# Will this change to a Trainium2 kernel pass its check?

The kernel runs 3 model parts in a row (fnetl, yuan, dsdec) on the 8 cores of one Trainium2 chip. It is written with Tile and Bass and kept as a source tree under src/, which a build step joins into one file. The check builds it, runs it in the instruction-level simulator with the race detector on, and compares the outputs with a reference. The source before the change passes.

## The change

~~~diff
--- a/src/common/places.py
+++ b/src/common/places.py
@@ -1,31 +1,31 @@
 PLACES = {
-    "f_mixed": 0, "d_lat.2": 0, "d_mix": 0, "y_recvb": 0, "d_y": 0, "d_opart": 128, "f_cos_d.3": 2560, "d_yT": 4096,
-    "vec_raw": 6656, "f_cos_t": 6784, "d_ql": 8192, "d_ctx": 8192, "d_pdiag": 8576, "y_cos_rows": 8960,
-    "f_part0": 8960, "f_y": 8960, "y_mixa": 8960, "y_sta": 8960, "d_qn": 8960, "d_krrow": 8960, "d_qr": 9088,
-    "d_krT": 9088, "d_newT": 9152, "f_xT1": 9216, "y_stalla": 9216, "parts_in": 9472, "d_part": 9472, "y_tail": 9472,
-    "vec_rows": 9856, "y_cos_rest": 10368, "f_x.3": 10496, "y_twice": 10496, "y_hsend": 11008, "y_n": 11648,
-    "f_x.1": 12544, "y_rows": 13568, "y_rsend": 13696, "f_xT0": 14592, "d_turn": 15232, "d_rope_vec": 15488,
-    "y_wu.3": 15616, "d_x4": 15616, "d_h4": 17152, "d_hid": 17920, "f_w_up.1": 21120, "f_part1": 21120,
-    "y_wd.1": 21120, "f_n": 25216, "d_wuv": 25216, "y_partb": 25216, "f_hid": 26240, "f_x.0": 27264, "f_cen": 27264,
-    "y_mallb": 27264, "d_wo.1": 27264, "f_sin_d.3": 29312, "d_latT.1": 31360, "d_pT": 31360, "f_b_b": 33408,
-    "d_wu.3": 34688, "y_wq.1": 35456, "y_mixb": 35456, "y_h2a": 35456, "y_stb": 35456, "y_ptb": 36480, "y_pa": 36480,
-    "y_sqb": 37248, "y_pta": 38528, "y_sqa": 38528, "f_recv1": 39552, "d_qrecv": 39552, "d_krraw": 40128,
-    "y_xallb": 40192, "d_pall": 40192, "d_rope_rows": 44800, "f_turned": 45056, "f_res": 46656, "y_sin_rest": 48064,
-    "y_wu.0": 48384, "d_new": 53888, "d_wd.3": 53888, "f_sin_t": 54912, "y_res": 54912, "d_h": 54912, "d_p": 54912,
-    "d_qsend": 56192, "d_rope": 56768, "d_qrp": 57024, "d_pnew": 57216, "d_which": 57408, "y_rot": 57472,
-    "y_mask": 57728, "y_wu.2": 57984, "f_cos_d.1": 63488, "y_stallb": 63488, "y_wd.4": 64512, "f_sin_d.2": 67584,
-    "d_lat.0": 68608, "d_wd.0": 68608, "f_cos_d.0": 71680, "d_wd.1": 72704, "f_g_b": 76800, "y_xalla": 76800,
-    "onesf": 78848, "y_wv.1": 79360, "y_xb": 79360, "d_sq": 80384, "d_gc": 81152, "y_xa": 82176, "d_x": 82432,
-    "ones": 83456, "y_wv.0": 83712, "y_hid": 83712, "d_wd.4": 87552, "f_sin_d.1": 87808, "d_lat.1": 87808,
-    "d_wd.5": 91648, "f_x.4": 91904, "f_x.2": 93952, "y_sin_rows": 96000, "d_ctxall": 96000, "y_wg.0": 96384,
-    "f_all1": 101888, "y_q": 101888, "d_latT.0": 101888, "d_wu.0": 101888, "y_v": 103168, "y_k": 104704,
-    "f_all0": 107008, "d_wd.2": 107392, "y_malla": 110080, "d_latT.2": 110080, "d_wu.2": 111488, "y_hall": 112128,
-    "f_cos_d.2": 117248, "y_cos": 117248, "d_rotn": 118272, "d_wg.2": 118272, "y_wk.1": 121344, "d_wkv": 121344,
-    "d_rotT": 123776, "d_wu.1": 123776, "y_wo.0": 125440, "f_w_up.0": 129536, "y_wd.2": 129920, "y_wu.1": 134016,
-    "y_resin": 139520, "d_wq.1": 139520, "d_wg.0": 139520, "y_wk.0": 140800, "y_sin": 144896, "f_w_down.0": 145536,
-    "y_wd.3": 145664, "y_wg.1": 149760, "ident": 155264, "y_wg.3": 155520, "f_w_down.1": 161024, "y_wd.5": 161024,
-    "vec": 165120, "power": 165312, "vec_blocks": 165376, "y_wg.2": 165568, "y_wo.1": 171072, "d_wo.0": 171072,
-    "f_sin_d.0": 175168, "y_wd.0": 175168, "f_recv0": 179264, "y_h": 179264, "d_wukT": 179264, "d_wg.1": 179264,
-    "d_wq.0": 181312, "y_wq.0": 184512, "d_wg.3": 184768, "f_own": 188608, "d_wuk": 188608,
+    "d_rope": 0, "d_pdiag": 0, "d_mix": 0, "d_h4": 0, "d_part": 0, "y_rot": 256, "d_gc": 256, "vec_raw": 512,
+    "y_cos": 512, "d_x4": 768, "d_rope_vec": 1152, "y_wg.3": 1280, "d_hid": 2304, "y_tail": 2304, "d_y": 2304,
+    "y_rows": 6400, "d_yT": 6400, "f_all0": 6784, "y_hsend": 6784, "y_sta": 6784, "d_sq": 6784, "y_mixa": 7040,
+    "y_sqa": 7296, "d_wuv": 7552, "y_rsend": 9600, "y_wd.3": 9600, "f_cen": 10880, "f_w_up.1": 11904, "y_q": 13696,
+    "y_hid": 13696, "f_y": 14976, "f_sin_d.2": 16000, "f_hid": 16000, "y_res": 17536, "d_h": 17536, "d_wg.2": 17536,
+    "d_qn": 18304, "d_krraw": 18304, "d_krrow": 18368, "d_qr": 18432, "d_wuk": 18816, "y_pa": 18816, "y_stb": 19584,
+    "f_x.3": 20096, "y_pta": 20864, "d_wukT": 20864, "y_sin": 21120, "y_sin_rows": 22144, "d_rope_rows": 22400,
+    "y_mask": 22656, "y_cos_rest": 22912, "y_cos_rows": 23040, "y_xa": 23040, "y_wg.2": 23296, "ident": 28800,
+    "y_wu.1": 29056, "ones": 34560, "f_all1": 34816, "y_n": 34816, "y_mallb": 34816, "d_wo.1": 34816,
+    "y_partb": 34816, "f_part0": 36864, "d_wo.0": 38912, "f_x.4": 39936, "y_twice": 39936, "f_sin_t": 41984,
+    "d_lat.0": 43008, "f_cos_d.1": 43264, "d_wd.1": 44288, "f_mixed": 47360, "y_recvb": 48384, "f_cos_t": 49920,
+    "f_w_up.0": 51200, "y_xallb": 51200, "f_w_down.0": 55296, "d_pall": 57856, "y_wg.0": 59392, "f_cos_d.2": 64896,
+    "y_wd.0": 64896, "y_hall": 68992, "d_wq.1": 68992, "d_wg.0": 68992, "f_xT1": 74112, "d_newT": 74496,
+    "d_opart": 74496, "d_krT": 74560, "y_sin_rest": 74752, "d_turn": 74880, "d_qsend": 75136, "d_ctx": 75264,
+    "vec": 75712, "f_x.0": 75904, "y_stallb": 75904, "y_xb": 76928, "onesf": 77952, "f_w_down.1": 78464, "d_x": 78464,
+    "y_wd.2": 79232, "f_xT0": 82560, "power": 83328, "y_wk.0": 83392, "y_wd.4": 83392, "f_g_b": 87488,
+    "y_wd.1": 87488, "f_res": 89536, "vec_rows": 90944, "d_ctxall": 91584, "y_wu.2": 91968, "f_sin_d.3": 97472,
+    "f_part1": 97472, "parts_in": 97472, "f_x.1": 101568, "d_ql": 103616, "y_stalla": 104384, "y_wg.1": 104640,
+    "d_which": 110144, "y_wu.3": 110208, "y_wu.0": 115712, "f_cos_d.3": 121216, "d_lat.2": 121216, "d_wd.3": 121216,
+    "f_cos_d.0": 125312, "d_wd.0": 125312, "d_pnew": 129408, "f_x.2": 129600, "y_xalla": 129600, "y_wv.1": 131648,
+    "y_ptb": 131648, "y_h2a": 131648, "y_sqb": 131648, "d_rotT": 131648, "d_wu.1": 131648, "y_mixb": 133696,
+    "f_own": 135744, "y_v": 135744, "vec_blocks": 137792, "y_wq.1": 137984, "y_wd.5": 137984, "y_wo.1": 142080,
+    "d_latT.2": 142080, "d_wu.2": 142080, "y_wq.0": 146176, "d_pT": 147584, "d_wd.2": 147584, "d_qrp": 150272,
+    "d_new": 150464, "f_sin_d.1": 151488, "d_lat.1": 151488, "d_wd.5": 151680, "f_n": 155584, "f_sin_d.0": 157632,
+    "d_rotn": 159680, "d_wg.1": 159680, "f_recv1": 162752, "y_h": 162752, "d_wkv": 162752, "d_latT.1": 165184,
+    "d_wu.0": 165184, "y_wo.0": 168000, "d_wu.3": 170688, "f_recv0": 172096, "y_k": 172096, "d_latT.0": 173376,
+    "d_wd.4": 176192, "y_wk.1": 177344, "y_resin": 181440, "d_wq.0": 181568, "d_wg.3": 181568, "y_wv.0": 182720,
+    "f_turned": 186816, "d_qrecv": 187712, "y_malla": 188288, "d_p": 188288, "f_b_b": 188416,
 }
 
--- a/src/common/stream.py
+++ b/src/common/stream.py
@@ -9,10 +9,17 @@
         self.ring = [tc.alloc_semaphore(f"stream_{i}") for i in range(RING)]
     def add(self, name, src, dst=None, clear=None):
         self.queue.append(Load(name, src, dst, clear))
+    def mark(self, name):
+        self.queue.append(name)
     def advance(self, stage):
-        now = -1 if stage is None else self.arena.plan.stages[stage]
-        while self.queue and self.arena.plan.free_after(self.queue[0].name) <= now:
+        self.now = -1 if stage is None else self.arena.plan.stages[stage]
+        while self.queue and not isinstance(self.queue[0], str) and self.arena.plan.free_after(self.queue[0].name) <= self.now:
             self.issue(self.queue.pop(0))
+    def gate(self, name, ap, stage):
+        assert self.queue[0] == name, self.queue[0]
+        self.queue.pop(0)
+        self.nc.sync.keepalive_nop([self.nc.sync.lower_ap(ap)])
+        self.advance(stage)
     def issue(self, load):
         tile = self.arena[load.name]
         sem = self.ring[self.issued % RING]
--- a/src/dsdec/plan.py
+++ b/src/dsdec/plan.py
@@ -25,7 +25,7 @@
     p.add("d_wkv", (P, KT * KVC + P - KVC), "y_attn", "d_q")
     p.add("d_gc", (B, C), "y_attn", "d_kv")
     p.add("d_wo", (P, HEADS, D), "d_in", "d_mix", parts=2)
-    p.add("d_wg", (P, KT, HIDC), "d_kv", "d_gu", parts=4)
+    p.add("d_wg", (P, KT, HIDC), ("d_kv", "d_kv", "d_attn", "d_attn"), "d_gu", parts=4)
     p.add("d_wu", (P, KT, HIDC), "d_ctx", "d_gu", parts=4)
     p.add("d_wd", (P, 6, D), "d_mix", "d_down", parts=6)
     p.add("d_rope", (P, P), "start", "d_kv")
@@ -37,7 +37,7 @@
     p.add("d_h", (P, KT, T), "d_in", "d_kv")
     p.add("d_qn", (P, HEADS, T), "d_q", "d_q")
     p.add("d_qr", (P, T), "d_q", "d_q")
-    p.add("d_qsend", (P, 8, SEND), "start", "d_q")
+    p.add("d_qsend", (P, 8, SEND), "start", "d_attn")
     p.add("d_qrecv", (P, 8, SEND), "y_qkv", "d_attn")
     p.add("d_krrow", (B, ROT), "d_kv", "d_kv")
     p.add("d_newT", (P, CT, B), "d_kv", "d_attn")
@@ -51,14 +51,14 @@
     p.add("d_pdiag", (ROWS, ROWS), "d_ctx", "d_ctx")
     p.add("d_pnew", (P, ROWS), "start", "d_ctx")
     p.add("d_which", (ROWS, B), "start", "d_ctx")
-    p.add("d_ctx", (P, 8, CT * B, 2), "d_ctx", "d_ctx")
+    p.add("d_ctx", (P, 8, CT * B, 2), "d_ctx", "d_gu")
     p.add("d_ctxall", (P, 8, CT * B, 2), "y_qkv", "d_mix")
     p.add("d_mix", (P, HEADS, T), "d_mix", "d_mix")
-    p.add("d_opart", (P, KT, T), "d_mix", "d_mix")
+    p.add("d_opart", (P, KT, T), "d_mix", "d_down")
     p.add("d_x4", (P, KT, T), "d_gu", "d_out", F32)
     p.add("d_h4", (P, KT, T), "d_gu", "d_gu")
     p.add("d_hid", (P, 6, T), "d_gu", "d_down")
-    p.add("d_part", (P, KT, T), "d_down", "d_down")
+    p.add("d_part", (P, KT, T), "d_down", "d_out")
     p.add("d_pall", (P, 8, KT, T), "d_gu", "d_out")
     p.add("d_yT", (P, KT, T), "d_out", "d_out")
     p.add("d_y", (T, D), "d_out", "d_out")
--- a/src/fnetl/plan.py
+++ b/src/fnetl/plan.py
@@ -23,13 +23,13 @@
     p.add("f_n", (ROWS, D), "f_dft", "f_dft")
     p.add("f_res", (P, DT * ROWS + PAD), "start", "f_out")
     for c in range(CHUNKS):
-        p.add(f"f_xT{c}", (P, KC, ROWS), "f_dft", "f_up")
+        p.add(f"f_xT{c}", (P, KC, ROWS), "f_dft", "f_down")
         p.add(f"f_all{c}", (P, 8, KC, ROWS), "f_dft", "f_up")
-        p.add(f"f_part{c}", (P, 8, KC, ROWS), "f_down", "f_down")
+        p.add(f"f_part{c}", (P, 8, KC, ROWS), "f_down", "f_out")
         p.add(f"f_recv{c}", (P, 8 * KC * ROWS + PAD), "start", "f_out")
     p.add("f_hid", (P, HT, T), "f_up", "f_down")
     p.add("f_cen", (ROWS, D), "f_out", "f_out", F32)
-    p.add("f_y", (ROWS, D), "f_out", "f_out")
+    p.add("f_y", (ROWS, D), "f_out", "y_attn")
 def loads(s, ins):
     s.add("f_cos_t", ins["fnetl_cos_t"][:, :])
     s.add("f_sin_t", ins["fnetl_sin_t"][:, :])
@@ -38,13 +38,13 @@
         for name, key in (("f_cos_d", "fnetl_cos_d"), ("f_sin_d", "fnetl_sin_d")):
             s.add(f"{name}.{i}", ins[key].rearrange("(p k) d -> p k d", p=P)[:, 2 * i : 2 * i + 2, :])
     in_parts(s, ins, "f_w_up", "fnetl_w_m0up", DT, 2)
-    in_parts(s, ins, "f_w_down", "fnetl_w_m0down", HT, 2)
 def in_parts(s, ins, name, key, tiles, parts):
     src = ins[key].rearrange("(p k) n -> p k n", p=P)
     per = tiles // parts
     for i in range(parts):
         s.add(f"{name}.{i}", src[:, per * i : per * (i + 1), :])
-def rows(s, ins):
+def late_loads(s, ins):
+    in_parts(s, ins, "f_w_down", "fnetl_w_m0down", HT, 2)
     s.add("f_g_b", ins["fnetl_g_b0"].rearrange("(o d) -> o d", o=1).to_broadcast([ROWS, D]))
     s.add("f_b_b", ins["fnetl_b_b0"].rearrange("(o d) -> o d", o=1).to_broadcast([ROWS, D]))
 
--- a/src/schedule.py
+++ b/src/schedule.py
@@ -26,6 +26,11 @@
     dplan.buffers(p)
     p.place()
     return p
+def gated_waits(s, ex, first, mark, ap, stage):
+    def last():
+        ex.wait(first + CHUNKS - 1)
+        s.gate(mark, ap, stage)
+    return [lambda c=c: ex.wait(first + c) for c in range(CHUNKS - 1)] + [last]
 def fnetl(tc, a, s, pool, ins, y0):
     nc = tc.nc
     outs_of = [a[f"f_all{c}"][:] for c in range(CHUNKS)] + [fmlp.received(a, c) for c in range(CHUNKS)]
@@ -45,7 +50,7 @@
         tables.masks(tc, a)
         dtables.build(tc, a)
         tables.ropes(tc, a)
-        fmlp.up(tc, a, [lambda c=c: ex.wait(c) for c in range(CHUNKS)])
+        fmlp.up(tc, a, gated_waits(s, ex, 0, "x1", a[f"f_all{CHUNKS - 1}"][:], "f_dft"))
         s.advance("f_up")
         for c in range(CHUNKS):
             fmlp.down(tc, a, c)
@@ -54,7 +59,7 @@
         s.advance("f_down")
         for k in range(8):
             qkv.fold(tc, a, "y_wq", k)
-        ffinish.run(tc, a, pool, [lambda c=c: ex.wait(CHUNKS + c) for c in range(CHUNKS)])
+        ffinish.run(tc, a, pool, gated_waits(s, ex, CHUNKS, "parts", fmlp.received(a, CHUNKS - 1), "f_down"))
         enter.scaled(tc, a, pool)
         ex.send(4, a["y_hall"][:], a["y_hsend"][:], GATHER, "R p k t -> S p R k t")
         enter.residual(tc, a)
@@ -65,7 +70,7 @@
         ex.send(6, y0[:, :], a["f_y"][:], GATHER, "R p d -> S (R p) d")
         for i in (4, 5, 6):
             ex.wait(i)
-    s.advance("f_out")
+    s.gate("y0", a["y_hall"][:], "f_out")
 def mlp_pieces(tc, a, ex, pool):
     def project():
         ex.wait(2)
@@ -159,18 +164,26 @@
     s.advance("b_rows")
     ex.wait(2)
     output.final(tc, a, outs[2])
+def load_order(s, ins):
+    fplan.loads(s, ins)
+    s.mark("x1")
+    fplan.late_loads(s, ins)
+    yplan.loads(s, ins)
+    yplan.attention_weights(s, ins)
+    yplan.gate_weights(s, ins)
+    s.mark("parts")
+    yplan.up_weights(s, ins)
+    s.mark("y0")
+    yplan.down_weights(s, ins)
+    dplan.cache_loads(s, ins)
+    dplan.weights(s, ins)
 def program(tc, ins, outs):
     nc = tc.nc
     with tc.tile_pool(name="arena", bufs=1) as sbuf, tc.tile_pool(name="banks", bufs=8, space=bass.MemoryType.PSUM) as psum, tc.tile_pool(name="small", bufs=2) as small, tc.tile_pool(name="work", bufs=1) as work:
         pool = Scratch(small, work)
         a = Arena(tc, make_plan(), sbuf, psum)
         s = Stream(tc, a)
-        fplan.loads(s, ins)
-        fplan.rows(s, ins)
-        yplan.loads(s, ins)
-        yplan.weights(s, ins)
-        dplan.cache_loads(s, ins)
-        dplan.weights(s, ins)
+        load_order(s, ins)
         y0 = nc.dram_tensor("y0_all", [640, 1024], BF16)
         y1 = nc.dram_tensor("y1_all", [8, 128, 3, 256], BF16)[:, :, :, :]
         with tc.manual_schedule(engines=ENGINES):
--- a/src/yuan/plan.py
+++ b/src/yuan/plan.py
@@ -16,7 +16,7 @@
     p.add("y_wo", (P, KT, 256), "start", "y_down", parts=2)
     p.add("y_wg", (P, KT, HIDC), "start", "d_mix", parts=4)
     p.add("y_wu", (P, KT, HIDC), "start", "d_mix", parts=4)
-    p.add("y_wd", (P, 6, D), "f_out", "d_down", parts=6)
+    p.add("y_wd", (P, 6, D), ("y_qkv",) * 3 + ("y_attn",) * 3, "d_down", parts=6)
     for n in ("y_cos", "y_sin"):
         p.add(f"{n}_rows", (P, 2, 64), "start", "f_up")
         p.add(f"{n}_rest", (64, 64), "start", "f_up")
@@ -25,8 +25,8 @@
     p.add("y_rot", (P, P), "start", "y_qkv")
     p.add("y_mask", (P, P), "start", "y_o")
     p.add("y_n", (80, 1024), "f_out", "f_out")
-    p.add("y_hsend", (P, 8, TOK), "f_out", "f_out")
-    p.add("y_rsend", (P, 4, 2, 2, TOK), "f_out", "f_out")
+    p.add("y_hsend", (P, 8, TOK), "f_out", "y_qkv")
+    p.add("y_rsend", (P, 4, 2, 2, TOK), "f_out", "y_qkv")
     p.add("y_hall", (P, 8, 8, TOK), "f_dft", "y_qkv")
     p.add("y_resin", (P, 8, 2, TOK), "f_dft", "y_qkv")
     p.add("y_res", (P, 2, T), "y_qkv", "y_down")
@@ -36,13 +36,13 @@
     p.add("y_v", (P, 3, HEADS * P), "y_qkv", "y_o")
     p.add("y_pta", (P, 3, P), "y_attn", "y_attn")
     p.add("y_ptb", (P, HEADS, 2, 256), "y_attn", "y_o")
-    p.add("y_mixa", (P, HEADS, 64), "y_attn", "y_attn")
-    p.add("y_mixb", (P, HEADS, 256), "y_attn", "y_o")
+    p.add("y_mixa", (P, HEADS, 64), "y_attn", "y_gu")
+    p.add("y_mixb", (P, HEADS, 256), "y_attn", "y_down")
     for g, n in (("a", 64), ("b", 256)):
         stage = {"a": "y_o", "b": "y_down"}[g]
         p.add(f"y_x{g}", (P, 2, n), stage, "b_rows")
         p.add(f"y_sq{g}", (P, 2, n), stage, stage)
-        p.add(f"y_st{g}", (1, n), stage, stage, F32)
+        p.add(f"y_st{g}", (1, n), stage, {"a": "y_down", "b": "d_kv"}[g], F32)
     p.add("y_h2a", (P, 8, 2, 64), "y_gu", "y_gu")
     p.add("y_malla", (P, 8, HEADS, 64), "y_qkv", "y_down")
     p.add("y_mallb", (P, 8, HEADS, 256), "y_qkv", "y_down")
@@ -53,15 +53,15 @@
     p.add("parts_in", (P, 8, KT, NEXT), "y_qkv", "d_gu")
     p.add("y_recvb", (P, 8, 2, BULK), "d_gu", "b_rows")
     p.add("y_hid", (P, 6, T), "y_gu", "d_down")
-    p.add("y_pa", (P, KT, NEXT), "y_down", "y_down")
-    p.add("y_partb", (P, 8, 2, BULK), "d_gu", "b_rows")
+    p.add("y_pa", (P, KT, NEXT), "y_down", "d_q")
+    p.add("y_partb", (P, 8, 2, BULK), "d_gu", "d_out")
     p.add("y_rows", (P, 3, 256), "b_rows", "b_rows")
     p.add("y_tail", (NEXT, D), "b_rows", "b_rows")
 def loads(s, ins):
     for name, key in (("y_cos", "yuan_cos"), ("y_sin", "yuan_sin")):
         s.add(f"{name}_rows", ins[key][:256, :].rearrange("(t p) e -> p t e", p=P))
         s.add(f"{name}_rest", ins[key][256:, :])
-def weights(s, ins):
+def attention_weights(s, ins):
     for w in "qkv":
         src = ins[f"yuan_w_{w}"].rearrange("(h p k) n -> p h k n", h=2, p=P)
         for h in range(2):
@@ -69,7 +69,10 @@
     src = ins["yuan_w_o"].rearrange("(k p) n -> p k n", p=P)
     for h in range(2):
         s.add(f"y_wo.{h}", src[:, 8 * h : 8 * h + 8])
+def gate_weights(s, ins):
     by_block(s, ins, "y_wg", "yuan_w_gate", 2)
+def up_weights(s, ins):
     by_block(s, ins, "y_wu", "yuan_w_up", 2)
+def down_weights(s, ins):
     by_rows(s, ins, "y_wd", "yuan_w_down", 6)
 
~~~

## Review

The diff moves loads behind marks, adds Stream.gate, and gives most tiles a new place in places.py. Starting from its src/schedule.py hunks: in which order do exchanges, waits, advances and loads stand in fnetl, and what do the gated waits replace?

~~~text
$ cat -n src/schedule.py | sed -n '1,80p'
1	from concourse import bass
2	from src.common import consts
3	from src.common.arena import Arena, Plan, Scratch
4	from src.common.base import BF16, ENGINES
5	from src.common.exchange import exchange
6	from src.common.ordering import Filler
7	from src.common.softmax import normalized
8	from src.common.stream import Stream
9	from src.dsdec import attend as dattend, cache, newkey, output, query, tables as dtables
10	from src.dsdec import plan as dplan
11	from src.dsdec.config import ROWS, SCALE
12	from src.fnetl import dft, finish as ffinish, mlp as fmlp
13	from src.fnetl import plan as fplan
14	from src.fnetl.config import CHUNKS
15	from src.yuan import attend, enter, finish as yfinish, mlp as ymlp, oproj, qkv, tables
16	from src.yuan import plan as yplan
17	from src.yuan.mlp import SLOTS
18	STAGES = ("start", "f_dft", "f_up", "f_down", "f_out", "y_qkv", "y_attn", "y_o", "y_gu", "y_down",
19	          "d_in", "d_q", "d_kv", "d_attn", "d_ctx", "d_mix", "d_gu", "d_down", "b_rows", "d_out", "end")
20	GATHER, TO_EACH = "repeat", "rearrange"
21	def make_plan():
22	    p = Plan(STAGES)
23	    consts.plan(p, "start", "end")
24	    fplan.buffers(p)
25	    yplan.buffers(p)
26	    dplan.buffers(p)
27	    p.place()
28	    return p
29	def fnetl(tc, a, s, pool, ins, y0):
30	    nc = tc.nc
31	    outs_of = [a[f"f_all{c}"][:] for c in range(CHUNKS)] + [fmlp.received(a, c) for c in range(CHUNKS)]
32	    outs_of += [a["y_hall"][:], a["y_resin"][:], y0[:, :]]
33	    with exchange(tc, outs_of, len(outs_of)) as ex:
34	        dft.turn_tables(nc, a)
35	        dft.mix_positions(nc, a)
36	        halves = dft.mix_features(nc, a)
37	        consts.widen(tc, a)
38	        dft.norm(nc, a, pool, halves)
39	        for c in range(CHUNKS):
40	            dft.turn_norm(nc, a, c)
41	            ex.send(c, a[f"f_all{c}"][:], a[f"f_xT{c}"][:], GATHER, "R p k t -> S p R k t")
42	        dft.residual(nc, a)
43	        s.advance("f_dft")
44	        consts.turn_blocks(tc, a)
45	        tables.masks(tc, a)
46	        dtables.build(tc, a)
47	        tables.ropes(tc, a)
48	        fmlp.up(tc, a, [lambda c=c: ex.wait(c) for c in range(CHUNKS)])
49	        s.advance("f_up")
50	        for c in range(CHUNKS):
51	            fmlp.down(tc, a, c)
52	            flat = a[f"f_part{c}"][:].rearrange("p s k t -> p s (k t)")
53	            ex.send(CHUNKS + c, fmlp.received(a, c), flat, TO_EACH, "R p S x -> S p R x")
54	        s.advance("f_down")
55	        for k in range(8):
56	            qkv.fold(tc, a, "y_wq", k)
57	        ffinish.run(tc, a, pool, [lambda c=c: ex.wait(CHUNKS + c) for c in range(CHUNKS)])
58	        enter.scaled(tc, a, pool)
59	        ex.send(4, a["y_hall"][:], a["y_hsend"][:], GATHER, "R p k t -> S p R k t")
60	        enter.residual(tc, a)
61	        ex.send(5, a["y_resin"][:].rearrange("p r m t -> p r (m t)"), a["y_rsend"][:].rearrange("p s d m t -> p (s d) (m t)"), TO_EACH, "R p S x -> S p R x")
62	        for w in "kv":
63	            for k in range(8):
64	                qkv.fold(tc, a, f"y_w{w}", k)
65	        ex.send(6, y0[:, :], a["f_y"][:], GATHER, "R p d -> S (R p) d")
66	        for i in (4, 5, 6):
67	            ex.wait(i)
68	    s.advance("f_out")
69	def mlp_pieces(tc, a, ex, pool):
70	    def project():
71	        ex.wait(2)
72	        oproj.run(tc, a, "b")
73	        ex.send(3, a["y_xallb"][:], a["y_xb"][:], GATHER, "R p m t -> S p R m t")
74	        ex.send(4, a["y_stallb"][:], a["y_stb"][:], GATHER, "R p t -> S (R p) t")
75	    def scale():
76	        ex.wait(3)
77	        ex.wait(4)
78	        ymlp.scale_input(tc, a, pool, "b")
79	    mlp = [project, scale] + [lambda j=j: ymlp.gate_up_b(tc, a, pool, j) for j in range(6)]
80	    return Filler(mlp + [lambda r=r, m=m: ymlp.down_b(tc, a, r, m) for r, m in SLOTS])
~~~

Each exchange wait for f_all stands in fmlp.up at line 48, after tables.masks, dtables.build and tables.ropes on lines 45 to 47. The diff queues the yplan.loads entries y_cos_rows and its kin behind mark x1, popped in that wait. From the diff's Stream hunk: how are loads issued, and how does a reader wait for one?

~~~text
$ cat -n src/common/stream.py | sed -n '1,50p'
1	from src.common.base import P
2	RING = 10
3	class Load:
4	    def __init__(self, name, src, dst, clear):
5	        self.name, self.src, self.dst, self.clear = name, src, dst, clear
6	class Stream:
7	    def __init__(self, tc, arena):
8	        self.tc, self.nc, self.arena, self.queue, self.issued = tc, tc.nc, arena, [], 0
9	        self.ring = [tc.alloc_semaphore(f"stream_{i}") for i in range(RING)]
10	    def add(self, name, src, dst=None, clear=None):
11	        self.queue.append(Load(name, src, dst, clear))
12	    def advance(self, stage):
13	        now = -1 if stage is None else self.arena.plan.stages[stage]
14	        while self.queue and self.arena.plan.free_after(self.queue[0].name) <= now:
15	            self.issue(self.queue.pop(0))
16	    def issue(self, load):
17	        tile = self.arena[load.name]
18	        sem = self.ring[self.issued % RING]
19	        self.issued += 1
20	        if load.clear:
21	            self.nc.gpsimd.memset(load.clear(tile), 0.0)
22	        with self.tc.tile_critical(name=f"load_{self.issued}", done={(sem, 16): [tile]}):
23	            self.nc.sync.dma_start(out=load.dst(tile) if load.dst else tile[:], in_=load.src).then_inc(sem, 16)
24	def by_block(s, ins, name, key, step):
25	    w = ins[key].rearrange("(b p m) n -> p b m n", p=P, m=2)
26	    for i in range(8 // step):
27	        view = lambda t: t[:].rearrange("p (b m) n -> p b m n", m=2)
28	        s.add(name if step == 8 else f"{name}.{i}", w[:, i * step : (i + 1) * step], view)
29	def by_rows(s, ins, name, key, tiles):
30	    w = ins[key]
31	    rows = w.shape[0]
32	    for i in range(tiles):
33	        n = min(P, rows - P * i)
34	        clear = (lambda t, n=n: t[: P - n, :, :]) if n < P else None
35	        s.add(f"{name}.{i}", w[P * i : P * i + n, :], lambda t, n=n: t[P - n :, 0, :], clear)
~~~

Question beside that of the Stream file: the diff puts y_cos_rows, y_cos_rest, y_sin_rows and y_sin_rest behind mark x1, while line 47 of src/schedule.py calls tables.ropes ahead of line 48. Which lines of src/ read or load those four tiles?

~~~text
$ grep -rnE '_rows"|_rest"|_rows\b.*y_|y_cos|y_sin|yuan_cos' src
src/schedule.py:19:          "d_in", "d_q", "d_kv", "d_attn", "d_ctx", "d_mix", "d_gu", "d_down", "b_rows", "d_out", "end")
src/schedule.py:87:    ex.send(1, y1.rearrange("r p t c -> r p (t c)"), a["y_rows"][:].rearrange("p t c -> p (t c)"), GATHER, "R p x -> S R p x")
src/schedule.py:159:    s.advance("b_rows")
src/common/consts.py:17:    p.add("vec_rows", (24, 256), first, "f_up")
src/common/consts.py:35:        nc.gpsimd.dma_start(out=arena["vec_rows"][8 * i : 8 * i + 8, :], in_=ins[name].rearrange("(b c) -> b c", b=8))
src/common/consts.py:42:        flip(nc, bank[:, m, :], arena["vec_rows"][:, m::2], arena["ident"][:24, :24])
src/common/places.py:3:    "vec_raw": 6656, "f_cos_t": 6784, "d_ql": 8192, "d_ctx": 8192, "d_pdiag": 8576, "y_cos_rows": 8960,
src/common/places.py:6:    "vec_rows": 9856, "y_cos_rest": 10368, "f_x.3": 10496, "y_twice": 10496, "y_hsend": 11008, "y_n": 11648,
src/common/places.py:7:    "f_x.1": 12544, "y_rows": 13568, "y_rsend": 13696, "f_xT0": 14592, "d_turn": 15232, "d_rope_vec": 15488,
src/common/places.py:13:    "y_xallb": 40192, "d_pall": 40192, "d_rope_rows": 44800, "f_turned": 45056, "f_res": 46656, "y_sin_rest": 48064,
src/common/places.py:20:    "d_wd.5": 91648, "f_x.4": 91904, "f_x.2": 93952, "y_sin_rows": 96000, "d_ctxall": 96000, "y_wg.0": 96384,
src/common/places.py:23:    "f_cos_d.2": 117248, "y_cos": 117248, "d_rotn": 118272, "d_wg.2": 118272, "y_wk.1": 121344, "d_wkv": 121344,
src/common/places.py:25:    "y_resin": 139520, "d_wq.1": 139520, "d_wg.0": 139520, "y_wk.0": 140800, "y_sin": 144896, "f_w_down.0": 145536,
src/dsdec/tables.py:6:        queue.dma_start(out=a["d_rope_rows"][j : j + 1, :, :], in_=ins[key][:, :].unsqueeze(1).to_broadcast([1, 4, 32]))
src/dsdec/tables.py:14:    flip(nc, bank[:], a["d_rope_rows"][:].rearrange("j i r -> j (i r)"), a["ident"][:2, :2])
src/dsdec/plan.py:33:    p.add("d_rope_rows", (2, 4, 32), "start", "f_up")
src/dsdec/plan.py:35:    p.add("d_x", (P, KT, T), "d_in", "b_rows")
src/yuan/tables.py:12:    for out in ("y_cos", "y_sin"):
src/yuan/tables.py:15:            nc.gpsimd.tensor_copy(twice[:, :2, half, :], a[f"{out}_rows"][:])
src/yuan/tables.py:16:            nc.gpsimd.tensor_copy(twice[:64, 2, half, :], a[f"{out}_rest"][:])
src/yuan/plan.py:20:    for n in ("y_cos", "y_sin"):
src/yuan/plan.py:21:        p.add(f"{n}_rows", (P, 2, 64), "start", "f_up")
src/yuan/plan.py:22:        p.add(f"{n}_rest", (64, 64), "start", "f_up")
src/yuan/plan.py:43:        p.add(f"y_x{g}", (P, 2, n), stage, "b_rows")
src/yuan/plan.py:54:    p.add("y_recvb", (P, 8, 2, BULK), "d_gu", "b_rows")
src/yuan/plan.py:57:    p.add("y_partb", (P, 8, 2, BULK), "d_gu", "b_rows")
src/yuan/plan.py:58:    p.add("y_rows", (P, 3, 256), "b_rows", "b_rows")
src/yuan/plan.py:59:    p.add("y_tail", (NEXT, D), "b_rows", "b_rows")
src/yuan/plan.py:61:    for name, key in (("y_cos", "yuan_cos"), ("y_sin", "yuan_sin")):
src/yuan/plan.py:62:        s.add(f"{name}_rows", ins[key][:256, :].rearrange("(t p) e -> p t e", p=P))
src/yuan/plan.py:63:        s.add(f"{name}_rest", ins[key][256:, :])
src/yuan/plan.py:74:    by_rows(s, ins, "y_wd", "yuan_w_down", 6)
src/yuan/finish.py:8:    nc.gpsimd.memset(a["y_rows"][:, 2, :], 0.0)
src/yuan/finish.py:15:        out = a["y_rows"][:n, t, :].rearrange("t (p m) -> t m p", m=2)
src/yuan/finish.py:25:    to_rows(nc, a, a["d_x"], a["y_tail"], NEXT, (nc.vector.tensor_copy, nc.scalar.copy))
src/yuan/qkv.py:21:    nc.vector.tensor_tensor(first[:], raw, a["y_cos"][:], ALU.mult)
src/yuan/qkv.py:25:    nc.vector.tensor_tensor(second[:], swapped[:], a["y_sin"][:], ALU.mult)
~~~

Stream.issue emits the dma_start at the point of the call inside tile_critical with done on a ring semaphore; src/yuan/tables.py lines 15 and 16 copy the rows and rest tiles on gpsimd. Following those hits: which function holds the copies, and does anything load or wait ahead of them there?

~~~text
$ cat -n src/yuan/tables.py | sed -n '1,50p'
1	from src.common.base import ALU, BF16, P
2	from src.common.halfturn import half_turn
3	from src.common.pe import flip
4	from src.yuan.config import MASKED, TILES
5	def masks(tc, a):
6	    nc = tc.nc
7	    half_turn(nc, a["y_rot"][:], 64)
8	    nc.gpsimd.memset(a["y_mask"][:], 0.0)
9	    nc.gpsimd.affine_select(out=a["y_mask"][:], in_=a["y_mask"][:], pattern=[[-1, P]], base=0, channel_multiplier=1, compare_op=ALU.is_ge, fill=MASKED)
10	def ropes(tc, a):
11	    nc = tc.nc
12	    for out in ("y_cos", "y_sin"):
13	        twice = a["y_twice"]
14	        for half in range(2):
15	            nc.gpsimd.tensor_copy(twice[:, :2, half, :], a[f"{out}_rows"][:])
16	            nc.gpsimd.tensor_copy(twice[:64, 2, half, :], a[f"{out}_rest"][:])
17	        bank = a.bank((P, 320), BF16)
18	        for t, (lo, n) in enumerate(TILES):
19	            flip(nc, bank[:, lo : lo + n], twice[:n, t, :, :].rearrange("p h e -> p (h e)"), a["ident"][:n, :n])
20	        nc.vector.tensor_copy(a[out][:], bank[:])
~~~

The Stream lines did not show how a tile is made. The issue method takes its tile from the arena object, imported in src/schedule.py from src/common/arena.py: when is a tile allocated, by the first user or by the loader, and how does place use the stages?

~~~text
$ cat -n src/common/arena.py | sed -n '1,80p'
1	from src.common.base import BF16, F32, P
2	from src.common.places import PLACES
3	SBUF_BYTES = 188 * 1024
4	BANK_BYTES = 2048
5	BANKS = 8
6	def size_of(dtype):
7	    return 4 if dtype == F32 else 2
8	class Buffer:
9	    def __init__(self, name, shape, dtype, first, last):
10	        self.name, self.shape, self.dtype, self.first, self.last, self.at = name, list(shape), dtype, first, last, None
11	        n = size_of(dtype)
12	        for s in self.shape[1:]:
13	            n *= s
14	        self.bytes = (n + 63) // 64 * 64
15	    def meets(self, other):
16	        return self.first <= other.last and other.first <= self.last
17	class Plan:
18	    def __init__(self, stages):
19	        self.stages = {s: i for i, s in enumerate(stages)}
20	        self.buffers, self.parts = {}, {}
21	    def add(self, name, shape, first, last, dtype=BF16, parts=1):
22	        assert name not in self.parts, name
23	        self.parts[name] = parts
24	        shape = list(shape)
25	        if parts > 1:
26	            assert shape[1] % parts == 0
27	            shape[1] //= parts
28	        for i in range(parts):
29	            one = f"{name}.{i}" if parts > 1 else name
30	            born = first[i] if isinstance(first, tuple) else first
31	            self.buffers[one] = Buffer(one, shape, dtype, self.stages[born], self.stages[last])
32	    def place(self):
33	        buffers = list(self.buffers.values())
34	        assert PLACES.keys() == self.buffers.keys(), sorted(PLACES.keys() ^ self.buffers.keys())
35	        for b in buffers:
36	            b.at = PLACES[b.name]
37	            assert b.at + b.bytes <= SBUF_BYTES, f"{b.name} ends at {b.at + b.bytes}"
38	        for i, b in enumerate(buffers):
39	            for o in buffers[:i]:
40	                assert not (b.meets(o) and b.at < o.at + o.bytes and o.at < b.at + b.bytes), f"{b.name} and {o.name} collide"
41	    def free_after(self, name):
42	        b = self.buffers[name]
43	        older = [o.last for o in self.buffers.values() if o is not b and o.at < b.at + b.bytes and b.at < o.at + o.bytes and o.last < b.first]
44	        return max(older, default=-1)
45	class Arena:
46	    def __init__(self, tc, plan, sbuf, psum):
47	        self.tc, self.plan, self.sbuf, self.psum, self.tiles = tc, plan, sbuf, psum, {}
48	    def __getitem__(self, name):
49	        if name not in self.tiles:
50	            b = self.plan.buffers[name]
51	            self.tiles[name] = self.sbuf.tile(b.shape, b.dtype, name=name, offset=b.at)
52	        return self.tiles[name]
53	    def at(self, name, k):
54	        parts = self.plan.parts[name]
55	        if parts == 1:
56	            return self[name][:, k]
57	        per = self.plan.buffers[f"{name}.0"].shape[1]
58	        return self[f"{name}.{k // per}"][:, k % per]
59	    def bank(self, shape, dtype=F32, name="bank"):
60	        n = 1
61	        for s in shape[1:]:
62	            n *= s
63	        assert n * size_of(dtype) <= BANK_BYTES and shape[0] <= P
64	        return self.psum.tile(list(shape), dtype, name=name, tag="bank")
65	class Scratch:
66	    def __init__(self, small, work):
67	        self.small, self.work = small, work
68	    def tile(self, shape, dtype, name):
69	        n = size_of(dtype)
70	        for s in shape[1:]:
71	            n *= s
72	        return (self.work if n > 1024 else self.small).tile(shape, dtype, name=name)
~~~

Line 48 of src/schedule.py hands the wait list to fmlp.up, imported from src/fnetl/mlp.py; the gate of mark x1 is emitted only when the last entry is called. At what point does up call the waits, and what does it read after them?

~~~text
$ cat -n src/fnetl/mlp.py | sed -n '1,60p'
1	from src.common.base import ACT, P
2	from src.common.consts import column
3	from src.common.pe import chain
4	from src.fnetl.config import CHUNKS, DT, HALF, HT, KC, ROWS
5	def up(tc, a, waits):
6	    nc = tc.nc
7	    banks = [[a.bank((P, 4, ROWS)) for _ in range(2)] for _ in range(HT)]
8	    for c in range(CHUNKS):
9	        waits[c]()
10	        for m in range(HT):
11	            for h in range(2):
12	                pairs = [(a.at("f_w_up", KC * c + j)[:, m::HT], a[f"f_all{c}"][:, 4 * h : 4 * h + 4, j, :]) for j in range(KC)]
13	                chain(nc, banks[m][h][:], pairs, first=c == 0, last=c == CHUNKS - 1)
14	    for m in range(HT):
15	        for h in range(2):
16	            out = a["f_hid"][:, m, h * HALF : (h + 1) * HALF].rearrange("p (r t) -> p r t", r=4)
17	            nc.scalar.activation(out, banks[m][h][:], ACT.Gelu_apprx_tanh, bias=column(a, "fnetl_b_m0up", m))
18	def down(tc, a, c):
19	    nc = tc.nc
20	    for j in range(KC):
21	        for h in range(2):
22	            bank = a.bank((P, 4, ROWS))
23	            cols = slice(h * HALF, (h + 1) * HALF)
24	            chain(nc, bank[:], ((a.at("f_w_down", m)[:, KC * c + j :: DT], a["f_hid"][:, m, cols]) for m in range(HT)))
25	            (nc.vector.tensor_copy if h else nc.scalar.copy)(a[f"f_part{c}"][:, 4 * h : 4 * h + 4, j, :], bank[:])
26	def received(a, c):
27	    return a[f"f_recv{c}"][:, : 8 * KC * ROWS].rearrange("p (r x) -> p r x", r=8)
~~~

tables.ropes has no load or wait ahead of its copies on lines 15 and 16, Arena allocates at the first user, and up calls its last wait only inside line 9. So y_cos_rows likely has a reader traced before its loader; how does the library treat a tile read without an earlier writer?

~~~text
$ grep -rnE '[Uu]ninit|[Uu]nwritten|never written|not written|no writer|before (it is|being|any) writ|read before|without (a )?(prior )?writ|wait_for_writer|last_writer|def keepalive_nop' lib/concourse
(library or docs, not printed)
~~~

Following the gate's assertion that the queue head equals the mark: the diff's fplan.loads entries must all be issued by the advance to f_dft on line 43 of src/schedule.py. What are the first stages, sizes and order of those tiles in src/fnetl/plan.py, so that free_after can be worked out?

~~~text
$ cat -n src/fnetl/plan.py | sed -n '1,50p'
1	from src.common.base import F32, MESH, P
2	from src.fnetl.config import CHUNKS, D, DT, HIDC, HT, KC, PAD, ROWS, T, TT
3	SPEC = {
4	    "fnetl_cos_t": (MESH, None),
5	    "fnetl_sin_t": (MESH, None),
6	    "fnetl_w_m0up": (None, MESH),
7	    "fnetl_b_m0up": (MESH,),
8	    "fnetl_w_m0down": (MESH, None),
9	}
10	def buffers(p):
11	    p.add("f_cos_t", (ROWS, T), "start", "f_dft")
12	    p.add("f_sin_t", (ROWS, T), "start", "f_dft")
13	    p.add("f_x", (P, TT, D), "start", "f_dft", parts=TT)
14	    p.add("f_own", (ROWS, D), "start", "f_dft")
15	    p.add("f_cos_d", (P, DT, D), "start", "f_dft", parts=4)
16	    p.add("f_sin_d", (P, DT, D), "start", "f_dft", parts=4)
17	    p.add("f_w_up", (P, DT, HIDC), "start", "f_up", parts=2)
18	    p.add("f_w_down", (P, HT, D), "start", "f_down", parts=2)
19	    p.add("f_g_b", (ROWS, D), "f_dft", "f_out")
20	    p.add("f_b_b", (ROWS, D), "f_dft", "f_out")
21	    p.add("f_turned", (P, TT, 2 * ROWS), "f_dft", "f_dft")
22	    p.add("f_mixed", (P, DT, 2 * ROWS), "f_dft", "f_dft")
23	    p.add("f_n", (ROWS, D), "f_dft", "f_dft")
24	    p.add("f_res", (P, DT * ROWS + PAD), "start", "f_out")
25	    for c in range(CHUNKS):
26	        p.add(f"f_xT{c}", (P, KC, ROWS), "f_dft", "f_up")
27	        p.add(f"f_all{c}", (P, 8, KC, ROWS), "f_dft", "f_up")
28	        p.add(f"f_part{c}", (P, 8, KC, ROWS), "f_down", "f_down")
29	        p.add(f"f_recv{c}", (P, 8 * KC * ROWS + PAD), "start", "f_out")
30	    p.add("f_hid", (P, HT, T), "f_up", "f_down")
31	    p.add("f_cen", (ROWS, D), "f_out", "f_out", F32)
32	    p.add("f_y", (ROWS, D), "f_out", "f_out")
33	def loads(s, ins):
34	    s.add("f_cos_t", ins["fnetl_cos_t"][:, :])
35	    s.add("f_sin_t", ins["fnetl_sin_t"][:, :])
36	    in_parts(s, ins, "f_x", "fnetl_x", TT, TT)
37	    for i in range(4):
38	        for name, key in (("f_cos_d", "fnetl_cos_d"), ("f_sin_d", "fnetl_sin_d")):
39	            s.add(f"{name}.{i}", ins[key].rearrange("(p k) d -> p k d", p=P)[:, 2 * i : 2 * i + 2, :])
40	    in_parts(s, ins, "f_w_up", "fnetl_w_m0up", DT, 2)
41	    in_parts(s, ins, "f_w_down", "fnetl_w_m0down", HT, 2)
42	def in_parts(s, ins, name, key, tiles, parts):
43	    src = ins[key].rearrange("(p k) n -> p k n", p=P)
44	    per = tiles // parts
45	    for i in range(parts):
46	        s.add(f"{name}.{i}", src[:, per * i : per * (i + 1), :])
47	def rows(s, ins):
48	    s.add("f_g_b", ins["fnetl_g_b0"].rearrange("(o d) -> o d", o=1).to_broadcast([ROWS, D]))
49	    s.add("f_b_b", ins["fnetl_b_b0"].rearrange("(o d) -> o d", o=1).to_broadcast([ROWS, D]))
~~~

The library grep pointed to check_uninitialized_reads in lib/concourse/bass_interp_rust.pyi lines 453 to 465: by default a read of unwritten bytes, or another tensor's, raises in the simulator. The fplan.loads tiles are all born at start. Does the Tile library or a docs page refuse such a read earlier, at trace or lowering?

~~~text
$ grep -rnE 'read.{0,60}(nobody|nothing|no (instruction|one|write)|never|before).{0,40}(wr(o|i)t|fill|load)|(nobody|nothing|no instruction) (wrote|has written|writes)|[Uu]ninitiali[sz]ed|[Uu]nwritten|in (the )?order of the (program|trace)|program order' docs
(library or docs, not printed)
~~~

The same question for the trace side: the earlier library grep gave one line of lib/concourse/tile.py and none about a read without a writer. Which checks in that file concern the writer or reader of a tile, and does any raise for a first access that is a read?

~~~text
$ grep -rnE '(raise|assert|Error\().*([Rr]ead|[Ww]rit|[Uu]ninit)|[Uu]nwritten|has no (producer|writer)|no (producer|writers?)\b|before.{0,20}writ' lib/concourse/tile.py
(library or docs, not printed)
~~~

Stream.advance of the diff stops at a mark, so only gate can release y_cos_rows and the three others. Where does src/ first call advance with None, and does any other place of src/ issue loads or pop the queue ahead of tables.ropes?

~~~text
$ grep -rnE '\.advance\(|\.issue\(|queue\.pop|fnetl\(tc|manual_schedule|\.ropes\(|cache_loads|y_twice' src
src/schedule.py:29:def fnetl(tc, a, s, pool, ins, y0):
src/schedule.py:43:        s.advance("f_dft")
src/schedule.py:47:        tables.ropes(tc, a)
src/schedule.py:49:        s.advance("f_up")
src/schedule.py:54:        s.advance("f_down")
src/schedule.py:68:    s.advance("f_out")
src/schedule.py:99:    s.advance("y_attn")
src/schedule.py:106:    s.advance("y_o")
src/schedule.py:112:    s.advance("y_gu")
src/schedule.py:117:    s.advance("y_down")
src/schedule.py:122:    s.advance("d_in")
src/schedule.py:126:    s.advance("d_q")
src/schedule.py:136:    s.advance("d_kv")
src/schedule.py:139:    s.advance("d_attn")
src/schedule.py:143:    s.advance("d_ctx")
src/schedule.py:149:    s.advance("d_mix")
src/schedule.py:153:    s.advance("d_gu")
src/schedule.py:157:    s.advance("d_down")
src/schedule.py:159:    s.advance("b_rows")
src/schedule.py:172:        dplan.cache_loads(s, ins)
src/schedule.py:176:        with tc.manual_schedule(engines=ENGINES):
src/schedule.py:183:            s.advance(None)
src/schedule.py:184:            s.advance("start")
src/schedule.py:185:            fnetl(tc, a, s, pool, ins, y0)
src/schedule.py:187:        with exchange(tc, windows, 10) as ex, tc.manual_schedule(engines=ENGINES):
src/schedule.py:189:            s.advance("y_qkv")
src/schedule.py:194:        with exchange(tc, [a["y_recvb"][:], y1.rearrange("r p t c -> r p (t c)"), a["d_pall"][:]], 3) as ex, tc.manual_schedule(engines=ENGINES):
src/common/stream.py:15:            self.issue(self.queue.pop(0))
src/common/places.py:6:    "vec_rows": 9856, "y_cos_rest": 10368, "f_x.3": 10496, "y_twice": 10496, "y_hsend": 11008, "y_n": 11648,
src/dsdec/plan.py:65:def cache_loads(s, ins):
src/yuan/tables.py:13:        twice = a["y_twice"]
src/yuan/plan.py:24:    p.add("y_twice", (P, 3, 2, 64), "f_up", "f_up")
~~~

Line 183 is the advance with None and 184 the one with start; both precede line 185, stop at x1, and the pop lies in src/common/stream.py, so nothing releases the four rope loads before line 47. The tile.py grep showed no refusal of a first read. lib/concourse/bass_primitives_rust.pyi line 177 declares keepalive_nop: does it accept the gate's call?

~~~text
$ cat -n lib/concourse/bass_primitives_rust.pyi | sed -n '165,215p'
(library or docs, not printed)
~~~

Lines 177 to 179 of the stub accept a list of arguments and a hint, which fits the gate's call. The lifetimes outside src/fnetl/plan.py and the internals of ex.wait were not opened and stay open. What does the check report for the rope tables, whose loads are traced after their readers?

## Verdict

1. The change re-places tiles, stretches lifetimes and queues loads behind marks x1, parts and y0. advance stops at a mark; gate pops it. 2. Before, the queue had no marks. The y_cos and y_sin rows and rest tiles are born at start, so free_after, which counts only tiles dying before birth, gives -1, and advance(None) on src/schedule.py line 183 issued them ahead of fnetl. 3. Now load_order puts yplan.loads after x1. Lines 183, 184 and 43 stop there. The pop comes in the last wait of fmlp.up (src/fnetl/mlp.py line 9), called on line 48. 4. tables.ropes on line 47 comes first: src/yuan/tables.py lines 15 and 16 copy y_cos_rows and y_cos_rest on gpsimd. Arena.__getitem__ only allocates, and done in Stream.issue is attached to a load traced later, so no writer precedes these reads. This fires: the simulator raises on unwritten bytes or another tensor's by default. A refusal at lowering weighs less: the tile.py grep showed none. 5. Gate assertions: fplan.loads are all start-born, hence issued before x1; closed for x1. For parts and y0 the births of y_wq, y_wk and y_wv were not read; open. 6. Shared bytes: Plan.place asserts against collisions of meeting lifetimes; whether each lifetime is long enough, and whether the nop in gate holds back the loads, stays open. These weigh less, since no fault was seen there. Outcome: bad read.

Forecast: bad read.

## The check

~~~text
tile_stack_fnetl_yuan_dsdec.py: 38 modules, 1398 lines
E   concourse.bass_interp.WorkerFailure: Worker process crashed during simulation: 2 (exit code 1), 3 (exit code 1), 5 (exit code 1)
E   Worker 2 raised RuntimeError: Attempt to read data for sbuf tensor y_cos_rows_431 (id: 61) accessed memory that's uninitialized [len(self.mem_ids) = 256]
E   caused by RuntimeError: in instruction I-432: OpDebugInfo(OpDebugInfoData { op_name: None, tensorizer_id: None, filename: Some("tile_stack_fnetl_yuan_dsdec.py"), lineno: Some(1097), bass_funcname: Some("yuan_tables__ropes"), kernel_name: Some("test_tile_stack_fnetl_yuan_dsdec:timed_kernel"), 
E   (The other workers' errors are in this exception's `raised`, and on stderr.)
1 failed
~~~

## Finding the cause

The run showed the answer: worker 2, core 1, reads y_cos_rows uninitialized in yuan_tables__ropes. Following load_order of the diff: how do its lines stand in the changed src/schedule.py, and in what order do the two advances and fnetl follow it?

~~~text
$ cat -n src/schedule.py | sed -n '160,215p'
160	    ex.send(2, a["d_pall"][:], a["d_part"][:], GATHER, "R p k t -> S p R k t")
161	    mlp.rest()
162	    s.advance("d_down")
163	    bulk_rows(tc, a, ex, y1, outs)
164	    s.advance("b_rows")
165	    ex.wait(2)
166	    output.final(tc, a, outs[2])
167	def load_order(s, ins):
168	    fplan.loads(s, ins)
169	    s.mark("x1")
170	    fplan.late_loads(s, ins)
171	    yplan.loads(s, ins)
172	    yplan.attention_weights(s, ins)
173	    yplan.gate_weights(s, ins)
174	    s.mark("parts")
175	    yplan.up_weights(s, ins)
176	    s.mark("y0")
177	    yplan.down_weights(s, ins)
178	    dplan.cache_loads(s, ins)
179	    dplan.weights(s, ins)
180	def program(tc, ins, outs):
181	    nc = tc.nc
182	    with tc.tile_pool(name="arena", bufs=1) as sbuf, tc.tile_pool(name="banks", bufs=8, space=bass.MemoryType.PSUM) as psum, tc.tile_pool(name="small", bufs=2) as small, tc.tile_pool(name="work", bufs=1) as work:
183	        pool = Scratch(small, work)
184	        a = Arena(tc, make_plan(), sbuf, psum)
185	        s = Stream(tc, a)
186	        load_order(s, ins)
187	        y0 = nc.dram_tensor("y0_all", [640, 1024], BF16)
188	        y1 = nc.dram_tensor("y1_all", [8, 128, 3, 256], BF16)[:, :, :, :]
189	        with tc.manual_schedule(engines=ENGINES):
190	            consts.build(tc, a)
191	            me = nc.gpsimd.partition_id()
192	            nc.gpsimd.dma_start(out=a["f_own"][:], in_=ins["fnetl_x"][bass.ds(me * 80, 80), :])
193	            consts.load(tc, a, ins)
194	            dtables.load(nc, nc.gpsimd, a, ins)
195	            ffinish.pads(nc, a)
196	            s.advance(None)
197	            s.advance("start")
198	            fnetl(tc, a, s, pool, ins, y0)
199	        windows = [a[n][:] for n in ("y_malla", "y_xalla", "y_mallb", "y_xallb", "y_stallb", "y_stalla", "parts_in", "d_qrecv", "d_ctxall")]
200	        with exchange(tc, windows, 10) as ex, tc.manual_schedule(engines=ENGINES):
201	            qkv.run(tc, a, pool)
202	            s.advance("y_qkv")
203	            cached, mlp = Filler(cache.pieces(tc, a)), mlp_pieces(tc, a, ex, pool)
204	            last_tokens(tc, a, s, ex, pool, cached, mlp)
205	            nc.sync.dma_start(out=outs[0][:, :], in_=y0[:, :])
206	            dsdec(tc, a, s, ex, pool, cached, mlp)
207	        with exchange(tc, [a["y_recvb"][:], y1.rearrange("r p t c -> r p (t c)"), a["d_pall"][:]], 3) as ex, tc.manual_schedule(engines=ENGINES):
208	            ends(tc, a, s, ex, pool, mlp, y1, outs)
~~~

The births of y_wq, y_wk and y_wv, and with them the head of the queue at mark parts, were left open. With the rope loads ahead of x1, which births do the tiles between x1 and parts have in src/yuan/plan.py, and does each allow its issue by f_down?

~~~text
$ cat -n src/yuan/plan.py | sed -n '1,80p'
1	from src.common.base import BLOCK_AXES, F32, MESH, P
2	from src.common.stream import by_block, by_rows
3	from src.yuan.config import BULK, D, HEADS, HIDC, KT, NEXT, T, TOK
4	SPEC = {
5	    "yuan_w_q": (None, MESH),
6	    "yuan_w_k": (None, MESH),
7	    "yuan_w_v": (None, MESH),
8	    "yuan_w_o": (None, BLOCK_AXES),
9	    "yuan_w_gate": (None, MESH),
10	    "yuan_w_up": (None, MESH),
11	    "yuan_w_down": (MESH, None),
12	}
13	def buffers(p):
14	    for w in "qkv":
15	        p.add(f"y_w{w}", (P, KT, HEADS * P), "start", "y_qkv", parts=2)
16	    p.add("y_wo", (P, KT, 256), "start", "y_down", parts=2)
17	    p.add("y_wg", (P, KT, HIDC), "start", "d_mix", parts=4)
18	    p.add("y_wu", (P, KT, HIDC), "start", "d_mix", parts=4)
19	    p.add("y_wd", (P, 6, D), ("y_qkv",) * 3 + ("y_attn",) * 3, "d_down", parts=6)
20	    for n in ("y_cos", "y_sin"):
21	        p.add(f"{n}_rows", (P, 2, 64), "start", "f_up")
22	        p.add(f"{n}_rest", (64, 64), "start", "f_up")
23	        p.add(n, (P, T), "f_up", "y_qkv")
24	    p.add("y_twice", (P, 3, 2, 64), "f_up", "f_up")
25	    p.add("y_rot", (P, P), "start", "y_qkv")
26	    p.add("y_mask", (P, P), "start", "y_o")
27	    p.add("y_n", (80, 1024), "f_out", "f_out")
28	    p.add("y_hsend", (P, 8, TOK), "f_out", "y_qkv")
29	    p.add("y_rsend", (P, 4, 2, 2, TOK), "f_out", "y_qkv")
30	    p.add("y_hall", (P, 8, 8, TOK), "f_dft", "y_qkv")
31	    p.add("y_resin", (P, 8, 2, TOK), "f_dft", "y_qkv")
32	    p.add("y_res", (P, 2, T), "y_qkv", "y_down")
33	    p.add("y_h", (P, 8, T), "y_qkv", "y_qkv")
34	    p.add("y_q", (P, HEADS, T), "y_qkv", "y_o")
35	    p.add("y_k", (P, HEADS, T), "y_qkv", "y_o")
36	    p.add("y_v", (P, 3, HEADS * P), "y_qkv", "y_o")
37	    p.add("y_pta", (P, 3, P), "y_attn", "y_attn")
38	    p.add("y_ptb", (P, HEADS, 2, 256), "y_attn", "y_o")
39	    p.add("y_mixa", (P, HEADS, 64), "y_attn", "y_gu")
40	    p.add("y_mixb", (P, HEADS, 256), "y_attn", "y_down")
41	    for g, n in (("a", 64), ("b", 256)):
42	        stage = {"a": "y_o", "b": "y_down"}[g]
43	        p.add(f"y_x{g}", (P, 2, n), stage, "b_rows")
44	        p.add(f"y_sq{g}", (P, 2, n), stage, stage)
45	        p.add(f"y_st{g}", (1, n), stage, {"a": "y_down", "b": "d_kv"}[g], F32)
46	    p.add("y_h2a", (P, 8, 2, 64), "y_gu", "y_gu")
47	    p.add("y_malla", (P, 8, HEADS, 64), "y_qkv", "y_down")
48	    p.add("y_mallb", (P, 8, HEADS, 256), "y_qkv", "y_down")
49	    p.add("y_xalla", (P, 8, 2, 64), "y_qkv", "d_mix")
50	    p.add("y_xallb", (P, 8, 2, 256), "y_qkv", "d_mix")
51	    p.add("y_stalla", (8, 64), "y_qkv", "d_mix", F32)
52	    p.add("y_stallb", (8, 256), "y_qkv", "d_mix", F32)
53	    p.add("parts_in", (P, 8, KT, NEXT), "y_qkv", "d_gu")
54	    p.add("y_recvb", (P, 8, 2, BULK), "d_gu", "b_rows")
55	    p.add("y_hid", (P, 6, T), "y_gu", "d_down")
56	    p.add("y_pa", (P, KT, NEXT), "y_down", "d_q")
57	    p.add("y_partb", (P, 8, 2, BULK), "d_gu", "d_out")
58	    p.add("y_rows", (P, 3, 256), "b_rows", "b_rows")
59	    p.add("y_tail", (NEXT, D), "b_rows", "b_rows")
60	def loads(s, ins):
61	    for name, key in (("y_cos", "yuan_cos"), ("y_sin", "yuan_sin")):
62	        s.add(f"{name}_rows", ins[key][:256, :].rearrange("(t p) e -> p t e", p=P))
63	        s.add(f"{name}_rest", ins[key][256:, :])
64	def attention_weights(s, ins):
65	    for w in "qkv":
66	        src = ins[f"yuan_w_{w}"].rearrange("(h p k) n -> p h k n", h=2, p=P)
67	        for h in range(2):
68	            s.add(f"y_w{w}.{h}", src[:, h])
69	    src = ins["yuan_w_o"].rearrange("(k p) n -> p k n", p=P)
70	    for h in range(2):
71	        s.add(f"y_wo.{h}", src[:, 8 * h : 8 * h + 8])
72	def gate_weights(s, ins):
73	    by_block(s, ins, "y_wg", "yuan_w_gate", 2)
74	def up_weights(s, ins):
75	    by_block(s, ins, "y_wu", "yuan_w_up", 2)
76	def down_weights(s, ins):
77	    by_rows(s, ins, "y_wd", "yuan_w_down", 6)
~~~

Lines 167 to 171 put yplan.loads behind mark x1; src/yuan/plan.py lines 15 to 22 show start births for the rope tiles, y_wq, y_wk, y_wv, y_wo and y_wg, so their free_after is -1 and they leave the queue before mark parts is popped. Does the kernel pass with yplan.loads moved ahead of mark x1?

The message names y_cos_rows, read uninitialized in tables.ropes, whose gpsimd copies stand on src/yuan/tables.py lines 15 and 16. load_order in src/schedule.py puts mark x1 on line 169 and yplan.loads on line 171. Stream.advance stops at a mark, so the advances on lines 196 and 197 and the one to f_dft in fnetl issue the fplan.loads entries and halt there. fnetl then calls tables.ropes, and fmlp.up after it; the last wait in fmlp.up calls gate and pops x1. The four rope loads are therefore traced after their readers, and no wait for these loads can precede the copies. The line that set it off is s.mark("x1") added ahead of yplan.loads.

~~~diff
--- a/src/schedule.py
+++ b/src/schedule.py
@@ -166,9 +166,9 @@
     output.final(tc, a, outs[2])
 def load_order(s, ins):
     fplan.loads(s, ins)
+    yplan.loads(s, ins)
     s.mark("x1")
     fplan.late_loads(s, ins)
-    yplan.loads(s, ins)
     yplan.attention_weights(s, ins)
     yplan.gate_weights(s, ins)
     s.mark("parts")
~~~

The four rope tiles have free_after -1, so advance(None) loads them ahead of tables.ropes and the uninitialized read goes away. The weights stay gated behind x1, parts and y0. The check likely passes; lifetimes and gate order that were not read remain a risk.

~~~text
tile_stack_fnetl_yuan_dsdec.py: 38 modules, 1398 lines
Relative error of output 0 in the simulator: 3.906e-03
Relative error of output 1 in the simulator: 7.314e-03
Relative error of output 2 in the simulator: 7.976e-03
1 passed
~~~

The fix was run again with one part left out at a time (lines of the changed kernel):
- src/schedule.py:169: needed; without it: E   AssertionError: Releasing unallocated Tile BassTileRelease(name='I-3625', opcode='TileRelease', engine=EngineType.SP, debug=OpDebugInfo(op_name=None, tensorizer_id=None, filename='
- src/schedule.py:171: not needed, the check passes without it.

What is left of the fix, which passes:

~~~diff
--- a/src/schedule.py
+++ b/src/schedule.py
@@ -166,6 +166,7 @@
     output.final(tc, a, outs[2])
 def load_order(s, ins):
     fplan.loads(s, ins)
+    yplan.loads(s, ins)
     s.mark("x1")
     fplan.late_loads(s, ins)
     yplan.loads(s, ins)
~~~

## Why

In load_order of src/schedule.py the change put mark x1 ahead of yplan.loads. Stream.advance stops at a mark, and x1 is popped in the last wait of fmlp.up, which fnetl calls after tables.ropes. So the loads of y_cos_rows and the three other rope tiles were traced after the gpsimd copies on lines 15 and 16 of src/yuan/tables.py that read them. The first run bears this out: worker 2, core 1, stopped in yuan_tables__ropes because y_cos_rows was uninitialized. Moving yplan.loads ahead of x1 passed; the reduced fix, which adds the call there and keeps the later one, passed too. In these runs the kernel passed where the rope tiles were first loaded ahead of tables.ropes, and failed where their first load was traced after it.

Read before the verdict: src/schedule.py:1-80, src/common/stream.py:1-50, src/yuan/tables.py:1-50, src/common/arena.py:1-80, src/fnetl/mlp.py:1-60, src/fnetl/plan.py:1-50, lib/concourse/bass_primitives_rust.pyi:165-215.
